# Will this change to a Trainium2 kernel pass its check?

The kernel runs 3 model parts in a row (gemma1b, dsv2, olmo1) on the 8 cores of one Trainium2 chip. It is written with Tile and Bass and kept as a source tree under src/, which a build step joins into one file. The check builds it, runs it in the instruction-level simulator with the race detector on, and compares the outputs with a reference. The source before the change passes.

## The change

~~~diff
--- a/src/common/lanes.py
+++ b/src/common/lanes.py
@@ -9,7 +9,8 @@
     def done(self, inst):
         inst.then_inc(self.sem, 1)
         self.count += 1
-        return Mark(self.sem, self.count)
+        self.last = Mark(self.sem, self.count)
+        return self.last
     def wait(self, *marks):
         want = {}
         for m in flat(marks):
--- a/src/common/stream.py
+++ b/src/common/stream.py
@@ -1,4 +1,6 @@
 from src.common.lanes import Mark
+def tiles(dram, k0, k1, p=128):
+    return dram[p * k0 : p * k1, :].rearrange("(k p) c -> p k c", p=p)
 class Stream:
     def __init__(self, k, depth=16):
         self.k, self.depth, self.count = k, depth, 0
--- a/src/dsv2/fold.py
+++ b/src/dsv2/fold.py
@@ -13,7 +13,7 @@
         sb.put("fold", [128, 384], F32, "D", LAST - 1536)
     dest, raw, n = sb[f"d_{what}"], sb[f"d_{what}_raw"], {"wkv": 192, "wq": 384}[what]
     temp = sb["fold"][:, 0:n]
-    dve.wait(k.m[f"d_{what}_raw"], k.m["gains1"], k.m.get("folded"))
+    dve.wait(k.m.get(f"d_{what}_raw"), k.m.get(("loaded", f"d_{what}_raw")), k.m["gains1"], k.m.get("folded"))
     if j < 7:
         a = ts(dve, temp, raw[:, j + 9, :], g[:, j + 9 : j + 10], ALU.mult)
         dve.wait(a)
@@ -24,7 +24,7 @@
             a = ts(dve, out, src, g[:, j : j + 1], ALU.mult)
     k.m["folded"] = k.m[f"d_{what}"] = a
 def fold_lift(k):
-    k.dve.wait(k.m["d_lift_raw"], k.m["gains1"])
+    k.dve.wait(k.m["loaded", "d_lift"], k.m["gains1"])
     for j in range(4):
         k.m["d_lift"] = ts(k.dve, k.sb["d_lift"][:, j, :], k.sb["d_lift"][:, j, :], k.g["d_c"][:, j : j + 1], ALU.mult)
 def turn_tables(k, bank):
--- a/src/dsv2/inputs.py
+++ b/src/dsv2/inputs.py
@@ -1,32 +1,31 @@
 import concourse.bass as bass
 from src.common.consts import Batch
 from src.common.kit import BF
+from src.common.stream import tiles
 from src.dsv2.config import FF, HIDDEN, PAD
 def load_small(k):
     batch = Batch(k, k.pool, "dsv2_small")
     for name in ("cos", "sin"):
         batch.load(k.sb.tiny(f"d_{name}", [128, 2, 32], BF)[:], k.ins[f"dsv2_{name}"].rearrange("(i p) c -> p i c", p=128))
     k.m["dsv2_small"] = batch.mark()
-def _tiles(k, name):
-    return k.ins[f"dsv2_{name}"].rearrange("(k p) c -> p k c", p=128)
 def load_kv(k, after=()):
-    kv, raw = _tiles(k, "w_kv"), k.sb["d_wkv_raw"]
+    kv, raw = tiles(k.ins["dsv2_w_kv"], 0, 16), k.sb["d_wkv_raw"]
     k.m["d_wkv_raw"] = [k.stream.load(raw[:, :, 0:128], kv[:, :, bass.ds((k.sp_pid // 2) * 128, 128)], after),
                         k.stream.load(raw[:, :, 128:192], kv[:, :, 512:576])]
-def load_queries(k, after=()):
-    k.m["d_wq_raw"] = k.stream.load(k.sb["d_wq_raw"][:], _tiles(k, "w_q"), after)
-    k.m["d_lift_raw"] = k.stream.load(k.sb["d_lift"][:], _tiles(k, "w_lift"))
-def load_wo(k, after=()):
-    k.m["d_wo"] = k.stream.load(k.sb["d_wo"][:], _tiles(k, "w_o"), after)
-def load_up(k, name, part, after):
-    out, tiles = k.sb[f"d_{name}"][:, 0 : 16 * FF].rearrange("p (k c) -> p k c", k=16), slice(8 * part, 8 * part + 8)
-    k.m.setdefault(f"d_{name}", []).append(k.stream.load(out[:, tiles, :], _tiles(k, f"w_{name}")[:, tiles, :], after))
+def load_tiles(k, name, k0, k1, after=()):
+    out = {"w_q": "d_wq_raw", "w_lift": "d_lift", "w_o": "d_wo"}[name]
+    k.m.setdefault(("loaded", out), []).append(k.stream.load(k.sb[out][:, k0:k1, :], tiles(k.ins[f"dsv2_{name}"], k0, k1), after))
+def load_up(k, name, k0, k1, after):
+    out = k.sb[f"d_{name}"][:, FF * k0 : FF * k1].rearrange("p (k c) -> p k c", c=FF)
+    k.m.setdefault(f"d_{name}", []).append(k.stream.load(out, tiles(k.ins[f"dsv2_w_{name}"], k0, k1), after))
 def pad(k, after):
     k.pool.wait(after)
     for name in ("d_gate", "d_up"):
         k.m["d_pad"] = k.pool.done(k.nc.gpsimd.memset(k.sb[name][:, 16 * FF : 16 * FF + PAD], 0.0))
-def load_down(k, after):
-    down, n = k.ins["dsv2_w_down"], HIDDEN[-1][1]
-    k.m["d_down"] = [k.stream.load(k.sb["d_down"][:, 0:5, :], down[0:640, :].rearrange("(k p) c -> p k c", p=128), after),
-                     k.stream.load(k.sb["d_down"][0:n, 5, :], down[640:684, :])]
+def load_down(k, k0, k1, after):
+    down, n, full = k.ins["dsv2_w_down"], HIDDEN[-1][1], min(k1, 5)
+    if k0 < full:
+        k.m.setdefault("d_down", []).append(k.stream.load(k.sb["d_down"][:, k0:full, :], tiles(down, k0, full), after))
+    if k1 == 6:
+        k.m.setdefault("d_down", []).append(k.stream.load(k.sb["d_down"][0:n, 5, :], down[640:684, :], after))
 
--- a/src/dsv2/mlp.py
+++ b/src/dsv2/mlp.py
@@ -25,6 +25,24 @@
     a = k.banks.free[bank] = tt(k.dve, sb["d_b"][0:size, slot, 0:n], k.banks.acc(bank, size, n), sb["r2"][0:size, c0 : c0 + n], ALU.mult)
     k.dve.wait(a, k.m["d_a free", slot])
     k.m["d_s free", slot] = k.m["d_hid", g, j] = tt(k.dve, sb["d_hid"][0:size, j, c0 : c0 + n], sb["d_s"][0:size, slot, 0:n], sb["d_b"][0:size, slot, 0:n], ALU.mult)
+def down_first(k, i, half, bank, on_act):
+    sb, (c0, n) = k.sb, GROUPS[0]
+    y = k.banks.acc(bank, 128, 4 * n).rearrange("p (s t) -> p s t", s=4)
+    k.pe.wait(k.m["d_down"], k.banks.free[bank])
+    for s in range(4):
+        m = 2 * (4 * half + s) + i
+        for j, (_, size) in enumerate(HIDDEN):
+            k.pe.wait(k.m["d_hid", 0, j])
+            t = mm(k, y[:, s, :], sb["d_down"][0:size, j, 128 * m : 128 * m + 128], sb["d_hid"][0:size, j, c0 : c0 + n], j == 0, j == 5,
+                   mark=j == 5)
+    lane, src = k.act if on_act else k.dve, sb["d_y_src0"]
+    lane.wait(t)
+    out = src[:, 4 * half : 4 * half + 4, i, :]
+    k.banks.free[bank] = act_copy(k, out, y) if on_act else copy(k.dve, out, y)
+    k.m["d_y part", half] = k.banks.free[bank]
+    if half:
+        k.m["d_y", 0, i] = k.exchange.scatter(sb["d_y_dst0"][:, :, i, :], src[:, :, i, :], "R p S t -> S p R t",
+                                              after=[k.m["d_y part", 0], k.m["d_y part", 1]])
 def down_tile(k, g, i, s, bank, on_act):
     sb, (c0, n) = k.sb, GROUPS[g]
     src, dst, m = sb[f"d_y_src{g}"], sb[f"d_y_dst{g}"], 2 * s + i
--- a/src/dsv2/out.py
+++ b/src/dsv2/out.py
@@ -5,7 +5,7 @@
 from src.dsv2.config import YT
 def w_o(k, banks, h):
     sb = k.sb
-    k.pe.wait(k.m["d_mix", h], k.m["d_wo"])
+    k.pe.wait(k.m["d_mix", h], k.m["loaded", "d_wo"])
     for m in (0, 1):
         k.pe.wait(k.banks.free[banks[m]] if h == 0 else None)
         for r in range(8):
--- a/src/gemma1b/inputs.py
+++ b/src/gemma1b/inputs.py
@@ -1,6 +1,7 @@
 import numpy as np
 import concourse.bass as bass
 from src.common.consts import NEVER, Batch, inline
+from src.common.stream import tiles
 from src.gemma1b.config import FF, HIDDEN, KT, PAD, WINDOW
 def masks():
     out = []
@@ -8,38 +9,36 @@
         gap = np.arange(p, 384, 2)[:, None] - np.arange(384)[None, :]
         out.append(np.where((gap >= 0) & (gap < WINDOW), 0.0, NEVER))
     return np.stack(out, axis=1)
-def _tiles(k, name):
-    return k.ins[f"gemma1b_{name}"].rearrange("(k p) c -> p k c", p=128)
 def load_x(k):
     x, cols = k.ins["gemma1b_x"].rearrange("(i p) d -> p i d", p=128), [slice(384 * i, 384 * i + 384) for i in range(3)]
     k.m["x"] = [k.stream.load(k.sb["x_tok"][:, :, c], x[:, :, c]) for c in cols]
+    k.m["cos"] = [k.stream.load(k.sb[name][:], k.ins[f"gemma1b_{name}"].rearrange("(i p) d -> p i d", p=128)) for name in ("cos", "sin")]
 def load_qkv(k):
     for name, cols in (("w_k", slice(0, 256)), ("w_q", slice(512, 768)), ("w_v", slice(256, 512))):
-        k.m[name] = k.stream.load(k.sb["w_qkv"][:, :, cols], _tiles(k, name))
+        k.m[name] = k.stream.load(k.sb["w_qkv"][:, :, cols], tiles(k.ins[f"gemma1b_{name}"], 0, KT))
 def load_out(k):
     rows, x48 = k.ins["gemma1b_x"], k.sb["x48"]
     k.m["x48"] = [k.stream.load(x48[0:32, :], rows[bass.ds(k.sp_pid * 32, 32), :]), k.stream.load(x48[32:48, :], rows[bass.ds(k.sp_pid * 16 + 256, 16), :])]
-    k.m["w_o"] = k.stream.load(k.sb["w_o"][:], _tiles(k, "w_o"))
-def hidden(k, name):
-    return k.sb[name][:, 0 : KT * FF].rearrange("p (k c) -> p k c", k=KT)
-def load_mlp(k, name, after=()):
-    if name != "w_down":
-        k.m[name] = k.stream.load(hidden(k, name), _tiles(k, name), after)
-        return
+    k.m["w_o"] = k.stream.load(k.sb["w_o"][:], tiles(k.ins["gemma1b_w_o"], 0, 8))
+def load_up(k, name, k0, k1, after=()):
+    out = k.sb[name][:, FF * k0 : FF * k1].rearrange("p (k c) -> p k c", c=FF)
+    k.m.setdefault(name, []).append(k.stream.load(out, tiles(k.ins[f"gemma1b_{name}"], k0, k1), after))
+def load_down(k, k0, k1, after=()):
     down, n = k.ins["gemma1b_w_down"], HIDDEN[-1][1]
-    k.m["w_down"] = [k.stream.load(k.sb["w_down"][:, 0:6, :], down[0:768, :].rearrange("(k p) c -> p k c", p=128), after),
-                     k.stream.load(k.sb["w_down"][0:n, 6, :], down[768:864, :])]
+    full = min(k1, 6)
+    if k0 < full:
+        k.m.setdefault("w_down", []).append(k.stream.load(k.sb["w_down"][:, k0:full, :], tiles(down, k0, full), after))
+    if k1 == 7:
+        k.m.setdefault("w_down", []).append(k.stream.load(k.sb["w_down"][0:n, 6, :], down[768:864, :], after))
 def pad(k):
     for name in ("w_gate", "w_up"):
         k.m["pad"] = k.pool.done(k.nc.gpsimd.memset(k.sb[name][:, KT * FF : KT * FF + PAD], 0.0))
 def load_small(k):
     sb = k.sb
-    a, c = Batch(k, k.act, "gemma_cos"), Batch(k, k.act, "gemma_own")
-    for name in ("cos", "sin"):
-        a.load(sb[name][:], k.ins[f"gemma1b_{name}"].rearrange("(i p) d -> p i d", p=128))
+    a, c = Batch(k, k.act, "gemma_gains"), Batch(k, k.act, "gemma_own")
     for i, name in enumerate(("g_kn", "g_qn")):
         a.load(sb["head_gains"][0:1, 256 * i : 256 * i + 256], k.ins[f"gemma1b_{name}"].rearrange("(a c) -> a c", a=1))
-    k.m["cos"] = a.mark()
+    k.m["g_n"] = a.mark()
     own, mask = bass.ds(k.act_pid % 2, 1), inline(k, "gemma_mask", masks())
     for name in ("cos", "sin"):
         src, t = k.ins[f"gemma1b_{name}"].rearrange("(i two) d -> i two d", two=2), sb[f"{name}_q"]
--- a/src/gemma1b/mlp.py
+++ b/src/gemma1b/mlp.py
@@ -31,6 +31,7 @@
     lane.wait(t)
     e = k.banks.free[bank] = act_copy(k, out, y) if on_act else copy(k.dve, out, y)
     k.m.setdefault(("y parts", g), []).append(e)
+    k.m[f"y{g} parts"] = k.pe.last
     if m % 3 == 2:
         part = slice(m - 2, m + 1)
         k.m["y", g, m // 3] = k.exchange.scatter(dst[:, :, part, :], src[:, :, part, :], "R p S k t -> S p R k t", after=k.m["y parts", g])
--- a/src/gemma1b/tables.py
+++ b/src/gemma1b/tables.py
@@ -1,7 +1,7 @@
 from src.common.kit import ALU
 from src.common.ops import mm, tt
 def spread_gains(k, bank):
-    k.pe.wait(k.m["cos"], k.m["ones"], k.banks.free[bank])
+    k.pe.wait(k.m["g_n"], k.m["ones"], k.banks.free[bank])
     k.m["head gains"] = mm(k, k.banks.acc(bank, 128, 512), k.sb["ones"][0:1, :], k.sb["head_gains"][0:1, :], True, True, mark=True)
 def build(k, what, bank, part=None):
     sb, dve = k.sb, k.dve
--- a/src/olmo1/attend.py
+++ b/src/olmo1/attend.py
@@ -47,7 +47,7 @@
     k.m["o_new v"] = k.banks.free[new_bank] = tt(k.dve, sb["o_qxk"][:], sb["o_vT"][:], w, ALU.mult)
 def mix(k, first, last, bank):
     sb, out = k.sb, k.banks.acc(bank, 128, PAIRS)
-    k.pe.wait(k.m["o_pT"], k.m["o_v", 0], k.m["o_v", 1], k.m["o_v", 2], k.banks.free[bank] if first == 0 else None)
+    k.pe.wait(k.m["o_pT"], k.m["o_v"], k.banks.free[bank] if first == 0 else None)
     for pair in range(first, last):
         v = sb["o_v0"][:, pair, :] if pair < 64 else sb["o_v1"][:, pair - 64, :]
         t = mm(k, out[:, pair : pair + 1], v, sb["o_pT"][:, pair : pair + 1], True, True, mark=pair == last - 1)
--- a/src/olmo1/inputs.py
+++ b/src/olmo1/inputs.py
@@ -1,13 +1,15 @@
+from src.common.stream import tiles
 from src.olmo1.config import CHUNK
 def load_keys(k, chunk, after):
     h, b = divmod(CHUNK * chunk, 48)
     k.m["keys", chunk] = k.stream.load(k.sb["o_keys"][:, chunk % 2], k.ins["olmo1_k_past"][b : b + CHUNK, h, :, :].rearrange("b s e -> s b e"), after)
-def load_projection(k, i, after):
-    name = "qkv"[i]
-    k.m["o_w raw", i] = k.stream.load(k.sb["o_w"][:, :, 256 * i : 256 * i + 256], k.ins[f"olmo1_w_{name}"].rearrange("(k p) c -> p k c", p=128), after)
+def load_projection(k, i, k0, k1, after):
+    out, name = k.sb["o_w"][:, k0:k1, 256 * i : 256 * i + 256], "qkv"[i]
+    k.m.setdefault(("o_w", i), []).append(k.stream.load(out, tiles(k.ins[f"olmo1_w_{name}"], k0, k1), after))
 def load_values(k, part, after):
-    h, b0, b1, out = ((0, 0, 48, k.sb["o_v0"][:, 0:48, :]), (1, 0, 16, k.sb["o_v0"][:, 48:64, :]), (1, 16, 48, k.sb["o_v1"][:]))[part]
-    k.m["o_v", part] = k.stream.load(out, k.ins["olmo1_v_past"][b0:b1, h, :, :].rearrange("b s e -> s b e"), after)
+    h, b = divmod(CHUNK * part, 48)
+    out = k.sb["o_v0"][:, CHUNK * part : CHUNK * part + CHUNK, :] if part < 4 else k.sb["o_v1"][:, CHUNK * (part - 4) : CHUNK * (part - 3), :]
+    k.m.setdefault("o_v", []).append(k.stream.load(out, k.ins["olmo1_v_past"][b : b + CHUNK, h, :, :].rearrange("b s e -> s b e"), after))
 def load_wo(k, after):
-    k.m["o_wo"] = k.stream.load(k.sb["o_wo"][:], k.ins["olmo1_w_o"].rearrange("(k p) c -> p k c", p=128), after)
+    k.m["o_wo"] = k.stream.load(k.sb["o_wo"][:], tiles(k.ins["olmo1_w_o"], 0, 16), after)
 
--- a/src/olmo1/plan.py
+++ b/src/olmo1/plan.py
@@ -5,7 +5,8 @@
     at = row("C", 0, ("o_v0", [128, 64, 128], BF), ("y1T", [128, 8, 2, 48], BF), ("o_c", [128, 16, 48], BF), ("o_sq", [128, 16, 48], BF),
              ("o_mix", [128, 8, 2, 48], BF))
     assert at <= 22656
-    row("C", 22656, ("o_keys", [128, 2, 16, 128], BF))
+    row("C", 0, ("o_keys", [128, 2, 16, 128], BF))
+    row("D", 30208, ("o_cg", [128, 16, 48], BF))
     at = row("D", 32768, ("o_v1", [128, 32, 128], BF), ("o_qk", [128, 4, 48], BF), ("o_vT", [128, 96], F32), ("o_q", [128, 96], BF),
              ("o_qxk", [128, 96], F32), ("o_s", [128, 96], F32))
     assert at <= 43712
--- a/src/olmo1/project.py
+++ b/src/olmo1/project.py
@@ -1,5 +1,5 @@
 from src.common.kit import ALU, BF, F32
-from src.common.norms import column_sums, over_tiles, squares
+from src.common.norms import column_sums, over_tiles, over_tokens, squares
 from src.common.ops import copy, mm, rsqrt, stt, ts, tt
 def prepare(k):
     sb, dve = k.sb, k.dve
@@ -9,11 +9,6 @@
     dve.wait(a)
     k.m["o_rot"] = stt(dve, sb.tiny("o_rot", [128, 128], BF)[:], k.c["swap128"], k.g["sin"], temp[:], ALU.mult, ALU.add)
     k.m["ones_f"] = k.pool.done(k.nc.gpsimd.memset(sb.tiny("ones_f", [128, 1], F32)[:], 1.0))
-def fold(k, i):
-    k.dve.wait(k.m["o_w raw", i], k.m["gains1"])
-    for j in range(16):
-        w = k.sb["o_w"][:, j, 256 * i : 256 * i + 256]
-        k.m["o_w", i] = ts(k.dve, w, w, k.g["o_a"][:, j : j + 1], ALU.mult)
 def send(k):
     k.m["y1T"] = k.exchange.gather(k.sb["y1T"][:], k.sb["y1b"][:, :, 0:48], "R p m t -> S p R m t", after=[k.m["y1b", 0, 0], k.m["y1b", 0, 1]])
 def center(k, bank):
@@ -21,13 +16,15 @@
     mean, t = column_sums(k, bank, [y[:, j, :] for j in range(16)], sb["over2048"][:], [k.m["y1T"], k.m["over2048"]])
     k.dve.wait(k.m["y1T"], t)
     k.m["o_c"] = k.banks.free[bank] = tt(k.dve, sb["o_c"][:], y, over_tiles(mean, 16), ALU.subtract)
+    k.dve.wait(k.m["o_c"])
+    k.m["o_cg"] = tt(k.dve, sb["o_cg"][:], sb["o_c"][:], over_tokens(k.g["o_a"], 48), ALU.mult)
     k.m["o_sq"] = squares(k, sb["o_c"][:], k.m["o_c"], sb["o_sq"][:])
 def project(k, i, bank):
     out = k.banks.acc(bank, 128, 288).rearrange("p (t b) -> p t b", t=6)
-    k.pe.wait(k.m["o_c"], k.m["o_w", i], k.banks.free[bank] if i == 0 else None)
+    k.pe.wait(k.m["o_cg"], k.m["o_w", i], k.banks.free[bank] if i == 0 else None)
     for part in (2 * i, 2 * i + 1):
         for j in range(16):
-            k.m["o_qkv"] = mm(k, out[:, part, :], k.sb["o_w"][:, j, 128 * part : 128 * part + 128], k.sb["o_c"][:, j, :], j == 0, j == 15, mark=j == 15)
+            k.m["o_qkv"] = mm(k, out[:, part, :], k.sb["o_w"][:, j, 128 * part : 128 * part + 128], k.sb["o_cg"][:, j, :], j == 0, j == 15, mark=j == 15)
 def token_scales(k, bank):
     sb = k.sb
     scale = sb.tiny("o_scale", [128, 48], F32)
--- a/src/schedule.py
+++ b/src/schedule.py
@@ -19,8 +19,8 @@
     act_tables.use(k, "exp")
     inputs.load_qkv(k)
     inputs.load_out(k)
-    inputs.load_mlp(k, "w_gate")
-    inputs.load_mlp(k, "w_up")
+    for k0 in (0, 3, 6):
+        inputs.load_up(k, "w_gate", k0, k0 + 3)
     inputs.pad(k)
     consts.load_second(k)
     d_inputs.load_small(k)
@@ -28,35 +28,37 @@
     consts.turn_gains(k, 0, 7)
     turn_x.turn_tile(k, 0)
     turn_x.turn_tile(k, 1)
-    tables.spread_gains(k, 7)
     for kt in range(2, 9):
         turn_x.turn_tile(k, kt)
         qkv.keys(k, kt - 2)
-        if kt in (3, 5, 7, 8):
-            tables.build(k, "k", 7, (3, 5, 7, 8).index(kt))
-        if kt in (4, 6, 8):
-            turn_x.token_squares(k, (4, 6, 8).index(kt))
+        if kt in (3, 5):
+            turn_x.token_squares(k, (3, 5).index(kt))
+    turn_x.token_squares(k, 2)
     qkv.keys(k, 7)
     qkv.keys(k, 8)
     turn_x.token_scales(k)
     qkv.project(k, "q", 0)
+    tables.spread_gains(k, 1)
+    tables.build(k, "k", 1)
     qkv.rotate(k, "k", 0, 0)
     qkv.project(k, "q", 1)
     qkv.rotate(k, "k", 1, 1)
     qkv.turn_rotated(k, "k", 0, 0)
-    tables.build(k, "q", 7)
+    tables.build(k, "q", 1)
     qkv.project(k, "v", 0)
     qkv.rotate(k, "k", 2, 0)
     qkv.turn_rotated(k, "k", 1, 1)
     qkv.rotate(k, "q", 0, 1)
     qkv.values(k, 0)
     qkv.project(k, "v", 1)
+    inputs.load_up(k, "w_up", 0, 3, k.pe.last)
     qkv.turn_rotated(k, "k", 2, 0)
     qkv.rotate(k, "q", 1, 0)
     qkv.turn_rotated(k, "q", 0, 1)
     attend.scores(k, 0, 2)
     qkv.values(k, 1)
     qkv.project(k, "v", 2)
+    inputs.load_up(k, "w_up", 3, 6, k.pe.last)
     qkv.turn_rotated(k, "q", 1, 0)
     attend.scores(k, 1, 3)
     qkv.values(k, 2)
@@ -65,35 +67,41 @@
     attend.turn_probs(k, 1, 5)
     attend.mix(k, 7)
 def gemma1b_out(k):
-    inputs.load_mlp(k, "w_down", k.m["mix"].ready)
-    d_inputs.load_kv(k, [k.m["kr", "q", 1], k.m["xo"]])
     consts.turn_gains(k, 1, 6)
     fold.turn_tables(k, 7)
+    inputs.load_up(k, "w_up", 6, 9, k.m["mix"])
+    inputs.load_down(k, 0, 3)
     out.w_o(k, 0)
     out.residual(k, 0, 1, 0)
-    d_inputs.load_queries(k, k.m["hT", 0].ready)
     out.residual(k, 1, 6, 0)
     act_tables.use(k, "gelu")
 def gemma1b_mlp(k):
     done = [k.m["x1", 1], k.m["y_attn"]]
-    d_inputs.load_wo(k)
-    for name in ("gate", "up"):
-        for part in (0, 1):
-            d_inputs.load_up(k, name, part, done)
+    paced = (
+        lambda after: (inputs.load_down(k, 3, 7, after),),
+        lambda after: (d_inputs.load_kv(k, [after, k.m["kr", "q", 1], k.m["xo"]]),),
+        lambda after: (d_inputs.load_tiles(k, "w_q", 0, 8, after),),
+        lambda after: (d_inputs.load_tiles(k, "w_q", 8, 16, after),),
+        lambda after: (d_inputs.load_tiles(k, "w_lift", 0, 4, after),),
+        lambda after: (d_inputs.load_tiles(k, "w_o", 0, 16, after),),
+        lambda after: (d_inputs.load_up(k, "gate", 0, 4, [after, *done]),),
+    )
     d_inputs.pad(k, done)
     for j in range(7):
+        paced[j](k.pe.last if j else k.m["hT", 0])
         mlp.up_tile(k, 0, j, ((2, 3)[j % 2], (4, 5)[j % 2]))
-        for i in {1: (0, 1), 2: (2, 3), 3: (4, 5), 4: (6, 7), 5: (8,)}.get(j, ()):
+        for i in {3: (0, 1, 2), 4: (3, 4, 5), 5: (6, 7, 8)}.get(j, ()):
             fold.fold_tile(k, "wkv", i)
-    fold.fold_tile(k, "wq", 0)
     for m in range(9):
         mlp.down_tile(k, 0, m, (6, 7, 0, 1)[m % 4], m % 2 == 1)
-        if m < 8:
-            fold.fold_tile(k, "wq", m + 1)
+        fold.fold_tile(k, "wq", m)
+        if m in (0, 3):
+            d_inputs.load_up(k, "gate", 4 + 4 * (m == 3), 8 + 4 * (m == 3), k.pe.last)
     fold.fold_lift(k)
     for j in range(3):
         mlp.up_tile(k, 1, j, ((2, 3)[j % 2], (4, 5)[j % 2]))
     act_tables.use(k, "exp")
+    d_inputs.load_up(k, "gate", 12, 16, k.m["y", 0, 2])
     finish.finish(k, 0, 1, 6)
     finish.hand_over(k, 7)
     act_tables.use(k, "gelu")
@@ -107,14 +115,14 @@
             o_inputs.load_keys(k, n // 2 + 2, k.m["keys read", n // 2])
 def dsv2_attention(k):
     k.m["kT free"] = [k.m["hid", 1, 6]]
-    for chunk in (0, 1):
-        o_inputs.load_keys(k, chunk, [k.m["folded"]])
     project.latents(k, 0)
     for part, bank in ((2, 1), (0, 2), (1, 3)):
         project.query_tile(k, part, bank)
     project.rotate_queries(k, 4)
     for m in range(9):
         mlp.down_tile(k, 1, m, (5, 6, 7)[m % 3], m % 2 == 1)
+    for k0 in (0, 4, 8, 12):
+        d_inputs.load_up(k, "up", k0, k0 + 4, k.m["kvT"])
     lift.latent_squares(k)
     lift.keys(k, 0, 0)
     lift.keys(k, 1, 1)
@@ -126,75 +134,81 @@
     lift.scale_keys(k, 1, 1)
     d_attend.scores(k, 0, 6)
     d_attend.scores(k, 1, 7)
-    turn_keys(k, 0, 1)
+    finish.finish(k, 1, 4, 5)
     for h in (0, 1):
         d_attend.turn_probs(k, h, h)
         d_attend.mix(k, h, 2 + h)
-    turn_keys(k, 2, 3)
-    finish.finish(k, 1, 0, 1)
     finish.rows(k, 0, (6, 7))
     finish.rows(k, 1, (0, 1))
+    d_inputs.load_down(k, 0, 2, [k.m["folded"], k.m["d_mix", 1]])
     d_out.w_o(k, (2, 3), 0)
     d_out.w_o(k, (2, 3), 1)
     d_out.residual(k, 0, 2)
     d_out.residual(k, 1, 3)
     d_out.send_sums(k, 6)
-    turn_keys(k, 4, 5, 6, 7)
     o_project.prepare(k)
 def dsv2_mlp_first(k):
+    d_inputs.load_down(k, 2, 4, k.m["xg", 1])
+    d_inputs.load_down(k, 4, 6, ())
+    o_w_free = [k.m["y", 1, 2].read, k.m["y0_rows", 1].read, k.m["y1 parts"]]
+    for k0 in (0, 8):
+        o_inputs.load_projection(k, 0, k0, k0 + 8, o_w_free)
     d_out.token_scales(k, 5)
     act_tables.use(k, "silu")
     for j in range(6):
         d_mlp.gate(k, 0, j, j % 2)
         d_mlp.up(k, 0, j, 2 + j % 2)
-        if j < 4:
-            turn_keys(k, 8 + j)
-    d_inputs.load_down(k, k.m["keys read", 5])
-    for i in (0, 1):
-        for s in range(8):
-            d_mlp.down_tile(k, 0, i, s, 4 + s % 4, s % 2 == 1)
+    for i in (0, 1):
+        for half in (0, 1):
+            d_mlp.down_first(k, i, half, 4 + 2 * i + half, half == 1)
 def dsv2_rest_and_olmo1(k):
     gate = lambda j: d_mlp.gate(k, 1, j, j % 2)
     up = lambda j: d_mlp.up(k, 1, j, 2 + j % 2)
-    after = [k.m["y", 1, 2].read, k.m["y0_rows", 1].read]
-    for i in range(3):
-        o_inputs.load_projection(k, i, after)
-    o_inputs.load_values(k, 0, ())
-    o_inputs.load_values(k, 1, ())
-    o_inputs.load_values(k, 2, ())
-    o_inputs.load_wo(k, ())
+    act_tables.use(k, "silu")
     gate(0), up(0)
     for i in (0, 1):
         d_mlp.finish(k, 0, i, 7)
     o_project.send(k)
+    act_tables.use(k, "exp")
+    for i in (1, 2):
+        for k0 in (0, 8):
+            o_inputs.load_projection(k, i, k0, k0 + 8, k.m["y1T"])
+    for c in (0, 1):
+        o_inputs.load_keys(k, c, k.m["d_y", 0, 1])
     gate(1), up(1)
-    act_tables.use(k, "exp")
     o_project.center(k, 4)
-    for i in range(3):
-        o_project.fold(k, i)
     gate(2)
     for i in range(3):
         o_project.project(k, i, 5)
     o_project.token_scales(k, 4)
+    turn_keys(k, 0, 1, 2, 3)
     up(2)
     o_project.rotate(k, 6, 5)
     gate(3)
+    turn_keys(k, 4, 5, 6, 7)
+    up(3)
+    turn_keys(k, 8, 9, 10, 11)
+    for part in (2, 3, 4, 5, 0, 1):
+        o_inputs.load_values(k, part, k.m["keys read", 5] if part == 0 else ())
+    o_inputs.load_wo(k, ())
+    gate(4)
     o_attend.scores(k, 0, 96, 4)
-    up(3)
+    up(4)
     o_attend.turn_scores(k, 4, 5, 6)
-    gate(4)
+    gate(5)
     o_attend.softmax(k, 5, 6)
-    up(4)
-    act_tables.use(k, "silu")
-    o_attend.turn_probs(k, 7, 6)
-    o_attend.mix(k, 0, 96, 4)
-    gate(5), up(5)
-    act_tables.use(k, "exp")
-    o_out.w_o(k, 4)
-    o_out.rows(k, 5)
+    up(5)
     for i in (0, 1):
         for s in range(8):
-            d_mlp.down_tile(k, 1, i, s, (0, 1, 2, 3, 6)[s % 5], s % 2 == 1)
+            d_mlp.down_tile(k, 1, i, s, (0, 1, 2, 3)[s % 4], s % 2 == 1)
+            if (i, s) == (0, 0):
+                o_attend.turn_probs(k, 7, 6)
+            if (i, s) == (0, 3):
+                o_attend.mix(k, 0, 96, 4)
+            if (i, s) == (1, 2):
+                o_out.w_o(k, 4)
+            if (i, s) == (1, 4):
+                o_out.rows(k, 5)
     for i in (0, 1):
         d_mlp.finish(k, 1, i, 7)
         rows.rows(k, i, i)
~~~

## Review

The diff moves o_keys from offset 22656 to offset 0 of row C, on top of the first half of o_v0, and places the new o_cg at offset 30208 of row D. Which tiles does each plan place in rows C and D, and at which offsets?

~~~text
$ grep -rnE 'row\(|sb\.put\(|def row|LAST|at <=|def (put|tiny)' src
src/olmo1/plan.py:4:    row("B", 0, ("o_kT", [128, 96, 128], BF), ("o_w", [128, 16, 768], BF))
src/olmo1/plan.py:5:    at = row("C", 0, ("o_v0", [128, 64, 128], BF), ("y1T", [128, 8, 2, 48], BF), ("o_c", [128, 16, 48], BF), ("o_sq", [128, 16, 48], BF),
src/olmo1/plan.py:7:    assert at <= 22656
src/olmo1/plan.py:8:    row("C", 22656, ("o_keys", [128, 2, 16, 128], BF))
src/olmo1/plan.py:9:    at = row("D", 32768, ("o_v1", [128, 32, 128], BF), ("o_qk", [128, 4, 48], BF), ("o_vT", [128, 96], F32), ("o_q", [128, 96], BF),
src/olmo1/plan.py:11:    assert at <= 43712
src/olmo1/plan.py:12:    row("D", 62176 - 8192, ("o_wo", [128, 16, 256], BF))
src/olmo1/plan.py:13:    row("D", 31744, ("o_e", [96, 128], F32), ("o_p", [96, 128], BF), ("o_pT", [128, 96], BF))
src/olmo1/out.py:12:def rows(k, bank):
src/gemma1b/plan.py:5:    row("A", 0, ("x_tok", [128, 3, 1152], BF), ("xT", [128, 9, 384], BF), ("w_qkv", [128, 9, 768], BF), ("w_o", [128, 8, 1152], BF))
src/gemma1b/plan.py:6:    row("B", 0, ("w_gate", [128, KT * FF + PAD], BF), ("w_up", [128, KT * FF + PAD], BF), ("w_down", [128, 7, 1152], BF))
src/gemma1b/plan.py:7:    row("C", 22656, ("junk", [128, 3, 1152], BF), ("x48", [48, 1152], BF))
src/gemma1b/plan.py:8:    at = row("D", 0, ("mask", [128, 2, 384], BF), ("cos", [128, 3, 128], BF), ("sin", [128, 3, 128], BF),
src/gemma1b/plan.py:13:    at = row("D", at, ("mix_src", [128, 8, 2, 24], BF), ("mix", [128, 8, 2, 24], BF), ("cos_q", [128, 2, 128], BF),
src/gemma1b/plan.py:15:    assert at <= 32768
src/gemma1b/plan.py:16:    at = row("D", 32768, ("xo", [128, 9, 48], BF), ("nsq", [128, 9, 48], BF), ("yg", [128, 9, 48], F32),
src/gemma1b/plan.py:19:    assert at <= 43712
src/gemma1b/plan.py:20:    row("D", 29824, ("y0_tok1", [16, 1152], BF))
src/gemma1b/plan.py:21:    at = row("D", 0, ("hT0", [128, 8, 9, 32], BF), ("hT1", [128, 8, 9, 16], BF), ("act1", [128, 2, 256], BF), ("hid", [128, 7, 384], BF))
src/gemma1b/plan.py:22:    at = row("D", at, ("y_src0", [128, 8, 9, 32], BF), ("y_dst0", [128, 8, 9, 32], BF), ("y_src1", [128, 8, 9, 16], BF),
src/gemma1b/plan.py:24:    assert at <= 29824
src/gemma1b/finish.py:21:def rows(k, g, banks):
src/common/arena.py:10:    def put(self, name, shape, dtype, zone, at):
src/common/arena.py:19:    def tiny(self, name, shape, dtype):
src/common/arena.py:25:    def row(self, zone, at, *items):
src/common/ops.py:27:def rowmax(k, out, a):
src/common/softmax.py:3:def row_softmax(k, name, parts, ready, scale):
src/dsv2/rows.py:2:def rows(k, m, bank):
src/dsv2/plan.py:5:    row("C", 0, ("d_wq", [128, 9, 384], BF), ("d_wkv", [128, 9, 192], BF), ("d_lift", [128, 4, 512], BF), ("d_wo", [128, 16, 256], BF),
src/dsv2/plan.py:7:    row("C", 27264, ("d_wq_raw", [128, 16, 384], BF), ("d_wkv_raw", [128, 16, 192], BF))
src/dsv2/plan.py:8:    row("A", 0, ("d_gate", [128, 16 * FF + PAD], BF), ("d_up", [128, 16 * FF + PAD], BF))
src/dsv2/plan.py:9:    row("D", 43712, ("yT", [128, 8, 9, 32], BF), ("r", [128, 8, 32], F32), ("kvT", [128, 8, 2, 128], BF), ("kv_src", [128, 2, 128], BF),
src/dsv2/plan.py:13:    row("D", 0, ("lat_sq", [128, 4, 256], BF), ("lat_r", [128, 256], F32), ("d_v", [128, 2, 256], BF), ("d_prob", [128, 2, 384], F32),
src/dsv2/plan.py:15:    row("D", 13312, ("d_mix", [128, 8, 2, 256], BF))
src/dsv2/plan.py:16:    row("D", 25600, ("xg_src", [128, 2, 256], BF))
src/dsv2/plan.py:17:    row("D", 27136, ("x2", [128, 2, 256], F32))
src/dsv2/plan.py:18:    row("D", 0, ("xg", [128, 8, 2, 256], BF), ("r2", [128, 256], F32), ("d_a", [128, 2, 256], F32), ("d_s", [128, 2, 256], BF),
src/dsv2/plan.py:20:    row("D", 43712, ("d_y_dst0", [128, 8, 2, 48], BF), ("d_y_dst1", [128, 8, 2, 208], BF), ("y1b", [128, 2, 256], BF),
src/dsv2/fold.py:3:LAST = 62176
src/dsv2/fold.py:13:        sb.put("fold", [128, 384], F32, "D", LAST - 1536)
(41 lines in all)
~~~

Listed: 40 of the 41 lines, with o_keys at C 22656, o_v1 at D 32768 and o_e at D 31744; the continuation lines of several rows were cut off. Which dsv2 tiles reach D 30208 or C 0 to 8192, and where do the rows of dsv2/plan.py end?

~~~text
$ cat -n src/dsv2/plan.py | sed -n '1,30p'
1	from src.common.kit import BF, F32
2	from src.dsv2.config import FF, PAD
3	def place(k):
4	    row = k.sb.row
5	    row("C", 0, ("d_wq", [128, 9, 384], BF), ("d_wkv", [128, 9, 192], BF), ("d_lift", [128, 4, 512], BF), ("d_wo", [128, 16, 256], BF),
6	        ("d_down", [128, 6, 2048], BF))
7	    row("C", 27264, ("d_wq_raw", [128, 16, 384], BF), ("d_wkv_raw", [128, 16, 192], BF))
8	    row("A", 0, ("d_gate", [128, 16 * FF + PAD], BF), ("d_up", [128, 16 * FF + PAD], BF))
9	    row("D", 43712, ("yT", [128, 8, 9, 32], BF), ("r", [128, 8, 32], F32), ("kvT", [128, 8, 2, 128], BF), ("kv_src", [128, 2, 128], BF),
10	        ("qn", [128, 2, 256], BF), ("q_raw", [128, 256], BF), ("q_rot", [128, 256], BF), ("d_t1", [128, 256], F32),
11	        ("d_t2", [128, 256], F32), ("d_cosT", [128, 256], BF), ("d_sinT", [128, 256], BF), ("d_mix_src", [128, 2, 256], BF),
12	        ("k_rot", [128, 256], BF), ("kn", [128, 2, 256], BF))
13	    row("D", 0, ("lat_sq", [128, 4, 256], BF), ("lat_r", [128, 256], F32), ("d_v", [128, 2, 256], BF), ("d_prob", [128, 2, 384], F32),
14	        ("d_probn", [128, 2, 384], BF), ("d_probT", [128, 2, 384], BF), ("x2_sq", [128, 2, 256], BF))
15	    row("D", 13312, ("d_mix", [128, 8, 2, 256], BF))
16	    row("D", 25600, ("xg_src", [128, 2, 256], BF))
17	    row("D", 27136, ("x2", [128, 2, 256], F32))
18	    row("D", 0, ("xg", [128, 8, 2, 256], BF), ("r2", [128, 256], F32), ("d_a", [128, 2, 256], F32), ("d_s", [128, 2, 256], BF),
19	        ("d_b", [128, 2, 256], BF), ("d_hid", [128, 6, 256], BF), ("d_y_src0", [128, 8, 2, 48], BF), ("d_y_src1", [128, 8, 2, 208], BF))
20	    row("D", 43712, ("d_y_dst0", [128, 8, 2, 48], BF), ("d_y_dst1", [128, 8, 2, 208], BF), ("y1b", [128, 2, 256], BF),
21	        ("y1_tok", [128, 2, 256], BF))
~~~

Row D 30208 to 31744 now holds the new o_cg, and C 0 to 8192 the moved o_keys, by the diff. In the unchanged schedule.py, which calls stand around turn_keys?

~~~text
$ cat -n src/schedule.py | sed -n '92,170p'
92	            fold.fold_tile(k, "wq", m + 1)
93	    fold.fold_lift(k)
94	    for j in range(3):
95	        mlp.up_tile(k, 1, j, ((2, 3)[j % 2], (4, 5)[j % 2]))
96	    act_tables.use(k, "exp")
97	    finish.finish(k, 0, 1, 6)
98	    finish.hand_over(k, 7)
99	    act_tables.use(k, "gelu")
100	    for j in range(3, 7):
101	        mlp.up_tile(k, 1, j, ((2, 3)[j % 2], (4, 5)[j % 2]))
102	    act_tables.use(k, "exp")
103	def turn_keys(k, *halves):
104	    for n in halves:
105	        o_keys.turn_half(k, n // 2, n % 2, (4, 5)[n % 2], n % 2 == 1)
106	        if n % 2 and n // 2 < 4:
107	            o_inputs.load_keys(k, n // 2 + 2, k.m["keys read", n // 2])
108	def dsv2_attention(k):
109	    k.m["kT free"] = [k.m["hid", 1, 6]]
110	    for chunk in (0, 1):
111	        o_inputs.load_keys(k, chunk, [k.m["folded"]])
112	    project.latents(k, 0)
113	    for part, bank in ((2, 1), (0, 2), (1, 3)):
114	        project.query_tile(k, part, bank)
115	    project.rotate_queries(k, 4)
116	    for m in range(9):
117	        mlp.down_tile(k, 1, m, (5, 6, 7)[m % 3], m % 2 == 1)
118	    lift.latent_squares(k)
119	    lift.keys(k, 0, 0)
120	    lift.keys(k, 1, 1)
121	    lift.latent_scales(k, 2)
122	    project.rotate_keys(k, 4)
123	    lift.values(k, 0, 3)
124	    lift.values(k, 1, 5)
125	    lift.scale_keys(k, 0, 0)
126	    lift.scale_keys(k, 1, 1)
127	    d_attend.scores(k, 0, 6)
128	    d_attend.scores(k, 1, 7)
129	    turn_keys(k, 0, 1)
130	    for h in (0, 1):
131	        d_attend.turn_probs(k, h, h)
132	        d_attend.mix(k, h, 2 + h)
133	    turn_keys(k, 2, 3)
134	    finish.finish(k, 1, 0, 1)
135	    finish.rows(k, 0, (6, 7))
136	    finish.rows(k, 1, (0, 1))
137	    d_out.w_o(k, (2, 3), 0)
138	    d_out.w_o(k, (2, 3), 1)
139	    d_out.residual(k, 0, 2)
140	    d_out.residual(k, 1, 3)
141	    d_out.send_sums(k, 6)
142	    turn_keys(k, 4, 5, 6, 7)
143	    o_project.prepare(k)
144	def dsv2_mlp_first(k):
145	    d_out.token_scales(k, 5)
146	    act_tables.use(k, "silu")
147	    for j in range(6):
148	        d_mlp.gate(k, 0, j, j % 2)
149	        d_mlp.up(k, 0, j, 2 + j % 2)
150	        if j < 4:
151	            turn_keys(k, 8 + j)
152	    d_inputs.load_down(k, k.m["keys read", 5])
153	    for i in (0, 1):
154	        for s in range(8):
155	            d_mlp.down_tile(k, 0, i, s, 4 + s % 4, s % 2 == 1)
156	def dsv2_rest_and_olmo1(k):
157	    gate = lambda j: d_mlp.gate(k, 1, j, j % 2)
158	    up = lambda j: d_mlp.up(k, 1, j, 2 + j % 2)
159	    after = [k.m["y", 1, 2].read, k.m["y0_rows", 1].read]
160	    for i in range(3):
161	        o_inputs.load_projection(k, i, after)
162	    o_inputs.load_values(k, 0, ())
163	    o_inputs.load_values(k, 1, ())
164	    o_inputs.load_values(k, 2, ())
165	    o_inputs.load_wo(k, ())
166	    gate(0), up(0)
167	    for i in (0, 1):
168	        d_mlp.finish(k, 0, i, 7)
169	    o_project.send(k)
170	    gate(1), up(1)
~~~

Printed: turn_keys gives turn_half banks 4 and 5 (105), while the diff puts turn_keys(0..3) between project on bank 5, token_scales on bank 4 and rotate(k, 6, 5). Hazards: bank 5 overwritten before rotate; C 0 to 8192 under d_wq, d_wkv and o_v0; d_down over raw tiles. When does project.py release bank 5?

~~~text
$ cat -n src/olmo1/project.py | sed -n '17,62p'
17	def send(k):
18	    k.m["y1T"] = k.exchange.gather(k.sb["y1T"][:], k.sb["y1b"][:, :, 0:48], "R p m t -> S p R m t", after=[k.m["y1b", 0, 0], k.m["y1b", 0, 1]])
19	def center(k, bank):
20	    sb, y = k.sb, k.sb["y1T"][:].rearrange("p r m t -> p (r m) t")
21	    mean, t = column_sums(k, bank, [y[:, j, :] for j in range(16)], sb["over2048"][:], [k.m["y1T"], k.m["over2048"]])
22	    k.dve.wait(k.m["y1T"], t)
23	    k.m["o_c"] = k.banks.free[bank] = tt(k.dve, sb["o_c"][:], y, over_tiles(mean, 16), ALU.subtract)
24	    k.m["o_sq"] = squares(k, sb["o_c"][:], k.m["o_c"], sb["o_sq"][:])
25	def project(k, i, bank):
26	    out = k.banks.acc(bank, 128, 288).rearrange("p (t b) -> p t b", t=6)
27	    k.pe.wait(k.m["o_c"], k.m["o_w", i], k.banks.free[bank] if i == 0 else None)
28	    for part in (2 * i, 2 * i + 1):
29	        for j in range(16):
30	            k.m["o_qkv"] = mm(k, out[:, part, :], k.sb["o_w"][:, j, 128 * part : 128 * part + 128], k.sb["o_c"][:, j, :], j == 0, j == 15, mark=j == 15)
31	def token_scales(k, bank):
32	    sb = k.sb
33	    scale = sb.tiny("o_scale", [128, 48], F32)
34	    var, t = column_sums(k, bank, [sb["o_sq"][:, j, :] for j in range(16)], sb["over2048"][:], [k.m["o_sq"]])
35	    k.act.wait(t)
36	    k.m["o_scale"] = k.banks.free[bank] = rsqrt(k, scale[:], scale[:], var, 1.0, sb["eps"][:])
37	def rotate(k, bank, qkv_bank):
38	    sb, dve = k.sb, k.dve
39	    qkv = k.banks.acc(qkv_bank, 128, 288).rearrange("p (t b) -> p t b", t=6)
40	    dve.wait(k.m["o_qkv"], k.m["o_scale"])
41	    a = tt(dve, sb["o_qk"][:], qkv[:, 0:4, :], over_tiles(sb["o_scale"][:], 4), ALU.mult)
42	    k.m["o_vT"] = k.banks.free[qkv_bank] = tt(dve, sb["o_vT"][:].rearrange("p (h b) -> p h b", h=2), qkv[:, 4:6, :], over_tiles(sb["o_scale"][:], 2), ALU.mult)
43	    k.pe.wait(a, k.m["o_rot"], k.banks.free[bank])
44	    rot = k.banks.acc(bank, 128, 192)
45	    t = mm(k, rot, sb["o_rot"][:], sb["o_qk"][:].rearrange("p a b -> p (a b)"), True, True, mark=True)
46	    dve.wait(t)
47	    k.m["o_q"] = copy(dve, sb["o_q"][:], rot[:, 0:96])
48	    dve.wait(k.m["o_q"])
49	    k.m["o_qxk"] = k.banks.free[bank] = tt(dve, sb["o_qxk"][:], sb["o_q"][:], rot[:, 96:192], ALU.mult)
~~~

Bank 5 holds the output of project until rotate, and turn_keys with banks 4 and 5 (schedule.py 105) moves between them by the diff. Which free mark does turn_half wait on, and what does it write in the bank and in o_kT?

~~~text
$ cat -n src/olmo1/keys.py | sed -n '1,20p'
1	from src.common.ops import act_copy, copy, turn
2	from src.olmo1.config import CHUNK
3	def turn_half(k, chunk, part, bank, on_act):
4	    sb = k.sb
5	    k.pe.wait(k.m["keys", chunk], k.banks.free[bank])
6	    for i in range(8):
7	        t = turn(k, k.banks.turn(bank, 128, 128, 128 * i), sb["o_keys"][:, chunk % 2, 8 * part + i, :], k.c["ident"], mark=i == 7)
8	    k.m["keys read", chunk] = t
9	    pair = CHUNK * chunk + 8 * part
10	    out, src = sb["o_kT"][:, pair : pair + 8, :].rearrange("p a s -> p (a s)"), k.banks.turn(bank, 128, 1024)
11	    lane = k.act if on_act else k.dve
12	    lane.wait(t, k.m["kT free"])
13	    e = k.banks.free[bank] = act_copy(k, out, src) if on_act else copy(k.dve, out, src)
14	    k.m.setdefault("o_kT", []).append(e)
~~~

project.py sets free[5] only at line 42, in rotate; keys.py:5 waits on free[bank] and rewrites the bank, so halves 1 and 3 likely overwrite the unread sums. How do the banks map to PSUM, and is each a tensor of its own?

~~~text
$ grep -rnE 'class Banks|def acc|def turn|psum|alloc_|[^.]banks\b.*=|self\.free|class Lane|tile_pool|TileContext|tile_critical' src
src/olmo1/attend.py:8:def turn_scores(k, s_bank, bank, new_bank):
src/olmo1/attend.py:37:def turn_probs(k, bank, new_bank):
src/olmo1/keys.py:3:def turn_half(k, chunk, part, bank, on_act):
src/main.py:24:    with tc.tile_critical(name="first"):
src/main.py:30:    with tc.tile_critical(name="second", done=done):
src/gemma1b/mlp.py:18:    k.banks.free[banks[1]] = k.m["act1 free", slot] = k.m["hid", g, j] = e
src/gemma1b/turn_x.py:5:def turn_tile(k, kt):
src/gemma1b/attend.py:13:def turn_probs(k, a, bank):
src/gemma1b/qkv.py:49:def turn_rotated(k, what, i, slot):
src/schedule.py:103:def turn_keys(k, *halves):
src/common/finished.py:3:        self.k, self.sem = k, k.tc.alloc_semaphore("finished")
src/common/arena.py:9:        nc.alloc_sbuf_tensor("arena", [128, sum(size for _, size in ZONES.values()) // 2], mybir.dt.bfloat16)
src/common/arena.py:17:        self.tensors[name] = self.nc.alloc_sbuf_tensor_at(name, list(shape), dtype, offset=BASE + start + at)
src/common/banks.py:2:class Banks:
src/common/banks.py:4:        self.f32 = [nc.alloc_psum_tensor(f"bank{b}", [128, 512], mybir.dt.float32) for b in range(8)]
src/common/banks.py:6:        self.free = [None] * 8
src/common/banks.py:7:    def acc(self, b, n, cols, first=0):
src/common/banks.py:9:    def turn(self, b, n, cols, first=0):
src/common/stream.py:5:        self.ring = [k.tc.alloc_semaphore(f"stream{i}") for i in range(depth)]
src/common/lanes.py:4:class Lane:
src/common/lanes.py:7:        self.sem = tc.alloc_semaphore(f"lane_{name}")
src/common/consts.py:27:        self.lane, self.sem, self.count = lane, k.tc.alloc_semaphore(name), 0
src/common/consts.py:59:def turn_gains(k, group, bank):
src/common/ops.py:5:def turn(k, out, in_, ident, mark=False):
src/common/exchange.py:9:        arrived, read = self.k.tc.alloc_semaphore(f"arrived{n}"), self.k.tc.alloc_semaphore(f"read{n}")
src/dsv2/fold.py:30:def turn_tables(k, bank):
src/dsv2/fold.py:42:    from_psum = lambda name, at: k.act.done(k.nc.scalar.copy(k.sb[name][:], k.banks.turn(bank, 128, 256, at)))
src/dsv2/fold.py:43:    from_psum("d_cosT", 0)
src/dsv2/fold.py:44:    k.m["d_tables"] = k.banks.free[bank] = from_psum("d_sinT", 256)
src/dsv2/attend.py:14:def turn_probs(k, h, bank):
src/dsv2/out.py:10:        k.pe.wait(k.banks.free[banks[m]] if h == 0 else None)
~~~

keys.py:13 publishes free[bank] after the copy, and project.py:27 reads it only for i of 0. Which lines in the whole of src/ set or wait on banks.free, so that a later mark for bank 5 could cover the sums of project?

~~~text
$ grep -rnE 'banks\.free' src
src/olmo1/project.py:23:    k.m["o_c"] = k.banks.free[bank] = tt(k.dve, sb["o_c"][:], y, over_tiles(mean, 16), ALU.subtract)
src/olmo1/project.py:27:    k.pe.wait(k.m["o_c"], k.m["o_w", i], k.banks.free[bank] if i == 0 else None)
src/olmo1/project.py:36:    k.m["o_scale"] = k.banks.free[bank] = rsqrt(k, scale[:], scale[:], var, 1.0, sb["eps"][:])
src/olmo1/project.py:42:    k.m["o_vT"] = k.banks.free[qkv_bank] = tt(dve, sb["o_vT"][:].rearrange("p (h b) -> p h b", h=2), qkv[:, 4:6, :], over_tiles(sb["o_scale"][:], 2), ALU.mult)
src/olmo1/project.py:43:    k.pe.wait(a, k.m["o_rot"], k.banks.free[bank])
src/olmo1/project.py:49:    k.m["o_qxk"] = k.banks.free[bank] = tt(dve, sb["o_qxk"][:], sb["o_q"][:], rot[:, 96:192], ALU.mult)
src/olmo1/attend.py:5:    k.pe.wait(k.m["o_q"], k.m["o_kT"], k.banks.free[bank] if first == 0 else None)
src/olmo1/attend.py:11:    a = k.banks.free[s_bank] = copy(k.dve, sb["o_s"][:], k.banks.acc(s_bank, 128, PAIRS))
src/olmo1/attend.py:12:    k.pe.wait(k.m["o_qxk"], k.m["ones_f"], k.banks.free[new_bank])
src/olmo1/attend.py:14:    k.pe.wait(a, k.m["ident_f"], k.banks.free[bank])
src/olmo1/attend.py:29:    k.banks.free[bank] = k.banks.free[new_bank] = a
src/olmo1/attend.py:39:    k.pe.wait(k.m["o_p"], k.banks.free[bank])
src/olmo1/attend.py:42:    k.m["o_pT"] = k.banks.free[bank] = copy(k.dve, sb["o_pT"][:], k.banks.turn(bank, 128, PAIRS))
src/olmo1/attend.py:43:    k.pe.wait(k.m["o_w_new"], k.banks.free[new_bank])
src/olmo1/attend.py:47:    k.m["o_new v"] = k.banks.free[new_bank] = tt(k.dve, sb["o_qxk"][:], sb["o_vT"][:], w, ALU.mult)
src/olmo1/attend.py:50:    k.pe.wait(k.m["o_pT"], k.m["o_v", 0], k.m["o_v", 1], k.m["o_v", 2], k.banks.free[bank] if first == 0 else None)
src/olmo1/attend.py:56:        a = k.banks.free[bank] = tt(k.dve, sb["o_q"][:], out, sb["o_qxk"][:], ALU.add)
src/olmo1/out.py:5:    k.pe.wait(k.m["o_mix"], k.m["o_wo"], k.banks.free[bank])
src/olmo1/out.py:11:    k.m["y2b"] = k.banks.free[bank] = tt(k.dve, y2[:], out, sb["y1b"][:, :, 0:48], ALU.add)
src/olmo1/out.py:14:    k.pe.wait(k.m["y2b"], k.banks.free[bank])
src/olmo1/out.py:18:    a = k.banks.free[bank] = copy(k.dve, tok[:], k.banks.turn(bank, 48, 256))
src/olmo1/keys.py:5:    k.pe.wait(k.m["keys", chunk], k.banks.free[bank])
src/olmo1/keys.py:13:    e = k.banks.free[bank] = act_copy(k, out, src) if on_act else copy(k.dve, out, src)
src/gemma1b/tables.py:4:    k.pe.wait(k.m["cos"], k.m["ones"], k.banks.free[bank])
src/gemma1b/tables.py:18:    k.banks.free[bank] = k.m["table", what]
src/gemma1b/mlp.py:9:        pe.wait(k.m["hT", g], k.m[w], k.m["pad"], k.banks.free[bank])
src/gemma1b/mlp.py:15:            a = k.banks.free[bank] = activate(k, sb["act1"][0:size, slot, 0:cols], k.banks.acc(bank, size, cols), ACT.Gelu_apprx_tanh)
src/gemma1b/mlp.py:18:    k.banks.free[banks[1]] = k.m["act1 free", slot] = k.m["hid", g, j] = e
src/gemma1b/mlp.py:24:    pe.wait(k.m["w_down"], k.banks.free[bank])
src/gemma1b/mlp.py:32:    e = k.banks.free[bank] = act_copy(k, out, y) if on_act else copy(k.dve, out, y)
src/gemma1b/mlp.py:41:        k.pe.wait(k.m["y", g, c], k.banks.free[bank])
src/gemma1b/turn_x.py:7:    k.pe.wait(k.m["x"][kt // 3], k.m["consts"], k.banks.free[b])
src/gemma1b/turn_x.py:14:    k.banks.free[b] = e
src/gemma1b/turn_x.py:39:    k.pe.wait(k.m["x48"], k.m["consts"], k.banks.free[bank])
src/gemma1b/turn_x.py:43:    k.m["xo"] = k.banks.free[bank] = copy(k.dve, k.sb["xo"][:], k.banks.turn(bank, 128, 432).rearrange("p (k t) -> p k t", k=KT))
src/gemma1b/finish.py:10:    k.banks.free[bank], a = after_norm(k, g, y, ready, k.g["g_m2"], sum_bank)
src/gemma1b/finish.py:26:        k.pe.wait(k.banks.free[b])
src/gemma1b/finish.py:30:        e = k.banks.free[b] = act_copy(k, sb[f"y0_tok{g}"][:, 128 * k0 : 128 * k1], k.banks.turn(b, n, 128 * (k1 - k0)))
src/gemma1b/attend.py:7:    k.pe.wait(k.m["kT"], k.m["qT"][a], k.m["own"], k.banks.free[bank])
src/gemma1b/attend.py:12:    k.m["prob", a], k.banks.free[bank] = row_softmax(k, f"g{a}", [(s, sb["prob"][0:n, a, :], sb["probn"][0:n, a, :])], t, SCALE)
(92 lines in all)
~~~

In the printed lines free[5] is set by rotate (project.py:42) and not by project. The banks are eight f32 PSUM tensors (banks.py:4). Does banks.turn address the same bytes as banks.acc, or a second tensor beside them?

~~~text
$ cat -n src/common/banks.py | sed -n '1,14p'
1	from concourse import mybir
2	class Banks:
3	    def __init__(self, nc):
4	        self.f32 = [nc.alloc_psum_tensor(f"bank{b}", [128, 512], mybir.dt.float32) for b in range(8)]
5	        self.bf16 = [t.bitcast(mybir.dt.bfloat16) for t in self.f32]
6	        self.free = [None] * 8
7	    def acc(self, b, n, cols, first=0):
8	        return self.f32[b][0:n, first : first + cols]
9	    def turn(self, b, n, cols, first=0):
10	        return self.bf16[b][0:n, first : first + cols]
~~~

Next to the bank question stands the order itself: project.py and keys.py reach the engines through the waits of k.pe, k.dve and k.act, and done. Does a Lane wait on its own engine and only for listed marks, or does it add any wait of its own?

~~~text
$ cat -n src/common/lanes.py | sed -n '1,40p'
1	class Mark:
2	    def __init__(self, sem, value):
3	        self.sem, self.value = sem, value
4	class Lane:
5	    def __init__(self, tc, eng, name):
6	        self.eng, self.name = eng, name
7	        self.sem = tc.alloc_semaphore(f"lane_{name}")
8	        self.count, self.seen = 0, {}
9	    def done(self, inst):
10	        inst.then_inc(self.sem, 1)
11	        self.count += 1
12	        return Mark(self.sem, self.count)
13	    def wait(self, *marks):
14	        want = {}
15	        for m in flat(marks):
16	            if m.value > max(want.get(id(m.sem), (0,))[0], self.seen.get(id(m.sem), 0)):
17	                want[id(m.sem)] = (m.value, m.sem)
18	        for key, (value, sem) in want.items():
19	            self.eng.wait_ge(sem, value)
20	            self.seen[key] = value
21	def flat(marks):
22	    for m in marks:
23	        if m is None:
24	            continue
25	        if isinstance(m, (list, tuple)):
26	            yield from flat(m)
27	        else:
28	            yield m
~~~

The race between the PE write of bank 5 and the DVE read in rotate and the reading of another tensor's bytes are both possible outcomes. Which lines of the libraries name the race and the stale read?

~~~text
$ grep -rnE '[Rr]ace.?detect|data race|DataRace|uninitiali[sz]ed|stale|RaceCondition|detect_race' lib/concourse
(library or docs, not printed)
~~~

lanes.py:13-20 adds no wait of its own, and banks.py:5 makes turn a bitcast of the acc bytes. rotate then overwrites free[5], losing the ACT mark of half 3 before half 5 writes bank 5. Do gate and up give PE or DVE a wait on ACT after half 3, or order rotate after half 3?

~~~text
$ cat -n src/dsv2/mlp.py | sed -n '1,40p'
1	from src.common.kit import ACT, ALU
2	from src.common.ops import act_copy, activate, copy, mm, tt
3	from src.dsv2.config import FF, GROUPS, HIDDEN
4	ORDER = [2 * r + m for m in (0, 1) for r in range(8)]
5	def _half(k, g, j, w, bank):
6	    c0, n = GROUPS[g]
7	    h0 = HIDDEN[j][0]
8	    k.pe.wait(k.m["d_pad"], k.m[w], k.banks.free[bank])
9	    for i, kt in enumerate(ORDER):
10	        k.pe.wait(k.m["xg", kt % 2])
11	        t = mm(k, k.banks.acc(bank, 128, n), k.sb[w][:, FF * kt + h0 : FF * kt + h0 + 128], k.sb["xg"][:, kt // 2, kt % 2, c0 : c0 + n],
12	               i == 0, i == 15, mark=i == 15)
13	    return t
14	def gate(k, g, j, bank):
15	    sb, (c0, n), size, slot = k.sb, GROUPS[g], HIDDEN[j][1], j % 2
16	    t = _half(k, g, j, "d_gate", bank)
17	    k.dve.wait(t, k.m["r2"], k.m.get(("d_a free", slot)))
18	    a = k.banks.free[bank] = tt(k.dve, sb["d_a"][0:size, slot, 0:n], k.banks.acc(bank, size, n), sb["r2"][0:size, c0 : c0 + n], ALU.mult)
19	    k.act.wait(a, k.m.get(("d_s free", slot)))
20	    k.m["d_a free", slot] = activate(k, sb["d_s"][0:size, slot, 0:n], sb["d_a"][0:size, slot, 0:n], ACT.Silu)
21	def up(k, g, j, bank):
22	    sb, (c0, n), size, slot = k.sb, GROUPS[g], HIDDEN[j][1], j % 2
23	    t = _half(k, g, j, "d_up", bank)
24	    k.dve.wait(t, k.m.get(("d_s free", slot)))
25	    a = k.banks.free[bank] = tt(k.dve, sb["d_b"][0:size, slot, 0:n], k.banks.acc(bank, size, n), sb["r2"][0:size, c0 : c0 + n], ALU.mult)
26	    k.dve.wait(a, k.m["d_a free", slot])
27	    k.m["d_s free", slot] = k.m["d_hid", g, j] = tt(k.dve, sb["d_hid"][0:size, j, c0 : c0 + n], sb["d_s"][0:size, slot, 0:n], sb["d_b"][0:size, slot, 0:n], ALU.mult)
28	def down_tile(k, g, i, s, bank, on_act):
29	    sb, (c0, n) = k.sb, GROUPS[g]
30	    src, dst, m = sb[f"d_y_src{g}"], sb[f"d_y_dst{g}"], 2 * s + i
31	    k.pe.wait(k.m["d_down"], k.banks.free[bank])
32	    for j, (_, size) in enumerate(HIDDEN):
33	        k.pe.wait(k.m["d_hid", g, j])
34	        t = mm(k, k.banks.acc(bank, 128, n), sb["d_down"][0:size, j, 128 * m : 128 * m + 128], sb["d_hid"][0:size, j, c0 : c0 + n],
35	               j == 0, j == 5, mark=j == 5)
36	    lane = k.act if on_act else k.dve
37	    lane.wait(t)
38	    out, y = src[:, s, i, :], k.banks.acc(bank, 128, n)
39	    e = k.banks.free[bank] = act_copy(k, out, y) if on_act else copy(k.dve, out, y)
40	    k.m.setdefault(("d_y parts", g), []).append(e)
~~~

mlp.py:24 makes DVE wait for up, which PE runs after half 3, so rotate reads after the overwrite; no printed line makes PE wait for the ACT copy of half 3 before half 5. Does the docs text describe the race detector as judging by semaphore order, or only by overlap in time?

~~~text
$ grep -rnE '[Rr]ace (detector|detection|condition)|[Dd]ata race|happens.before|vector clock|orders? them' docs
(library or docs, not printed)
~~~

The docs (memories/02-psum.md line 206) answer: in the simulator, two engines that touch the same PSUM bank in the same quadrant with no order between them raise an error, whichever bytes they use. Left to learn: does the run report bank 5 as a race before any comparison of values, and do the unclosed hazards stay quiet?

## Verdict

1. The diff puts turn_keys(0, 1, 2, 3) between project on bank 5 and rotate(k, 6, 5). schedule.py:105 sends odd halves to bank 5, copied by ACT; previously halves 0 to 7 were turned in dsv2_attention and halves 8 to 11 in dsv2_mlp_first.
2. project.py:25-30 publishes no free mark, and rotate releases bank 5 at line 42. keys.py:5 therefore passes on an older mark, and halves 1 and 3 overwrite the unread sums; banks.py:5 makes both views the same bytes.
3. up(2) makes DVE wait for PE (mlp.py:24) after half 3, so rotate reads after the overwrite: values would be wrong.
4. rotate then replaces free[5], the ACT mark of half 3, with its own DVE mark. Between half 3 and half 5 the printed lines give PE no ACT mark to wait for. The ACT marks that they give DVE there come from gate(2), gate(1) and token_scales (o_scale, project.py:36 and 40), and all precede half 3. The ACT read of half 3 and the PE write of half 5 are unordered, as are that ACT read and the DVE reads of bank 5 in rotate.
5. The detector likely raises this first, before outputs are compared.
6. Open: o_keys at C 0, o_cg at D 30208, d_down over d_wq_raw, and stream order; the code deciding these was not all read, and they weigh less than bank 5.

Forecast: data race.

## The check

~~~text
tile_stack_gemma1b_dsv2_olmo1.py: 42 modules, 1476 lines
E   concourse.bass_interp.WorkerRaceCondition: Worker process crashed during simulation: 1 (exit code 1), 2 (exit code 1), 3 (exit code 1), 4 (exit code 1), 5 (exit code 1), 6 (exit code 1), 7 (exit code 1), 8 (exit code 1)
E   Worker 1 raised bass_rust.PsumBankConflict: PSUM bank conflict (core 0): DVE READ(bank5) and the earlier Activation READ(bank5) both use PSUM bank 5, partitions 0-31, and nothing orders them: the earlier instruction is Activation instruction #122 and engine DVE is only synchronized with Activation instructions through #121. Two engines may not access one 2048-byte PSUM bank within the same 32-partition quadrant at the same time, reads included and whether or not their bytes overlap (here partitions 0-127 on Activation and 0-127 on DVE): the bank is one single-ported RAM per partition and the hardware does not arbitrate. On trn2 the NEFF runs to completion and NRT reports TRAINIUM_NC_ERROR_TYPE_PSUM_COLLISION (NRT_EXEC_COMPLETED_WITH_ERR, code 1004), a colliding read can return corrupted data and a colliding Activation or DVE write is mostly dropped; measured for every pairing of a PE write, an Activation read or write and a DVE read or write in one block, clean across quadrants and across banks. Order the two with a semaphore wait, or put them on different banks. (neuron-cc's sch
E   Prior Instruction I-2736 : ACT Activation wait:S[lane_pe]>=184 out=[dt.bfloat16@timed_kernel/o_kT_188_set+3072:[[12288, 128], [1, 1024]]] in=[dt.bfloat16@bank5_set:[[1024, 128], [1, 1024]], 0, 1, 0] func=ActivationFunctionType.Copy  update:S[lane_act]++1 layer=timed_kernel
E   Current Instruction I-2762 : DVE TensorTensor wait:S[lane_act]>=110 out=[dt.bfloat16@timed_kernel/o_qk_198_set:[[192, 128], [1, 192]]] in=[dt.float32@bank5_set:[[512, 128], [1, 192]], dt.float32@timed_kernel/o_scale_2667_set:[[48, 128], [0, 4], [1, 48]]] op=AluOpType.mult  update:S[lane_dve]++1 layer=timed_kernel
E   Prior READ AP: PhysicalAccessPattern(ap=[[1024, 128], [1, 1024]], offset=0, dtype=dt.bfloat16, dynamic_ap_info=None, memref='bank5', memsetref='bank5_set', shape_register=None, bass_ap=None)
E   Current READ AP: PhysicalAccessPattern(ap=[[512, 128], [1, 192]], offset=0, dtype=dt.float32, dynamic_ap_info=None, memref='bank5', memsetref='bank5_set', shape_register=None, bass_ap=None)
E   Prior Instruction Traceback:
E     File "test_sim_stack_gemma1b_dsv2_olmo1.py", line 1161, in test_tile_stack_gemma1b_dsv2_olmo1
E       _rtest()
E     File "test_sim_stack_gemma1b_dsv2_olmo1.py", line 867, in test_tile_stack_gemma1b_dsv2_olmo1
E       _ret = tile_stack_gemma1b_dsv2_olmo1_kernel(tc, ins, outs)
E     File "src/main.py:31, in tile_stack_gemma1b_dsv2_olmo1_kernel
E       schedule__second(k)
E     File "src/schedule.py:224, in schedule__second
E       schedule__dsv2_rest_and_olmo1(k)
E     File "src/schedule.py:184, in schedule__dsv2_rest_and_olmo1
E       schedule__turn_keys(k, 0, 1, 2, 3)
E     File "src/schedule.py:113, in schedule__turn_keys
E       olmo1_keys__turn_half(k, n // 2, n % 2, (4, 5)[n % 2], n % 2 == 1)
E     File "src/olmo1/keys.py:13, in olmo1_keys__turn_half
E       e = k.banks.free[bank] = common_ops__act_copy(k, out, src) if on_act else common_ops__copy(k.dve, out, src)
E     File "src/common/ops.py:12, in common_ops__act_copy
E       return common_ops__activate(k, out, in_, common_kit__ACT.Copy, scale=scale)
E     File "src/common/ops.py:10, in common_ops__activate
E       return k.act.done(k.nc.scalar.activation(out, in_, func, scale=scale, accum_out=accum, **kw))
E   Current Instruction Traceback:
E     File "test_sim_stack_gemma1b_dsv2_olmo1.py", line 1161, in test_tile_stack_gemma1b_dsv2_olmo1
E       _rtest()
E     File "test_sim_stack_gemma1b_dsv2_olmo1.py", line 867, in test_tile_stack_gemma1b_dsv2_olmo1
E       _ret = tile_stack_gemma1b_dsv2_olmo1_kernel(tc, ins, outs)
E     File "src/main.py:31, in tile_stack_gemma1b_dsv2_olmo1_kernel
E       schedule__second(k)
E     File "src/schedule.py:224, in schedule__second
E       schedule__dsv2_rest_and_olmo1(k)
E     File "src/schedule.py:186, in schedule__dsv2_rest_and_olmo1
E       olmo1_project__rotate(k, 6, 5)
E     File "src/olmo1/project.py:38, in olmo1_project__rotate
E       a = common_ops__tt(dve, sb["o_qk"][:], qkv[:, 0:4, :], common_norms__over_tiles(sb["o_scale"][:], 4), common_kit__ALU.mult)
E     File "src/common/ops.py:14, in common_ops__tt
E       return lane.done(lane.eng.tensor_tensor(out=out, in0=a, in1=b, op=op))
E   (The other workers' errors are in this exception's `raised`, and on stderr.)
1 failed
~~~

## Finding the cause

The run names the DVE read in rotate and the ACT copy of half 3, both on bank 5, in schedule.py 184 and 186. To choose the smallest cure: which banks do the calls of the changed dsv2_rest_and_olmo1 use between project and rotate, and is another bank idle?

~~~text
$ cat -n src/schedule.py | sed -n '146,225p'
146	    d_out.residual(k, 0, 2)
147	    d_out.residual(k, 1, 3)
148	    d_out.send_sums(k, 6)
149	    o_project.prepare(k)
150	def dsv2_mlp_first(k):
151	    d_inputs.load_down(k, 2, 4, k.m["xg", 1])
152	    d_inputs.load_down(k, 4, 6, ())
153	    o_w_free = [k.m["y", 1, 2].read, k.m["y0_rows", 1].read, k.m["y1 parts"]]
154	    for k0 in (0, 8):
155	        o_inputs.load_projection(k, 0, k0, k0 + 8, o_w_free)
156	    d_out.token_scales(k, 5)
157	    act_tables.use(k, "silu")
158	    for j in range(6):
159	        d_mlp.gate(k, 0, j, j % 2)
160	        d_mlp.up(k, 0, j, 2 + j % 2)
161	    for i in (0, 1):
162	        for half in (0, 1):
163	            d_mlp.down_first(k, i, half, 4 + 2 * i + half, half == 1)
164	def dsv2_rest_and_olmo1(k):
165	    gate = lambda j: d_mlp.gate(k, 1, j, j % 2)
166	    up = lambda j: d_mlp.up(k, 1, j, 2 + j % 2)
167	    act_tables.use(k, "silu")
168	    gate(0), up(0)
169	    for i in (0, 1):
170	        d_mlp.finish(k, 0, i, 7)
171	    o_project.send(k)
172	    act_tables.use(k, "exp")
173	    for i in (1, 2):
174	        for k0 in (0, 8):
175	            o_inputs.load_projection(k, i, k0, k0 + 8, k.m["y1T"])
176	    for c in (0, 1):
177	        o_inputs.load_keys(k, c, k.m["d_y", 0, 1])
178	    gate(1), up(1)
179	    o_project.center(k, 4)
180	    gate(2)
181	    for i in range(3):
182	        o_project.project(k, i, 5)
183	    o_project.token_scales(k, 4)
184	    turn_keys(k, 0, 1, 2, 3)
185	    up(2)
186	    o_project.rotate(k, 6, 5)
187	    gate(3)
188	    turn_keys(k, 4, 5, 6, 7)
189	    up(3)
190	    turn_keys(k, 8, 9, 10, 11)
191	    for part in (2, 3, 4, 5, 0, 1):
192	        o_inputs.load_values(k, part, k.m["keys read", 5] if part == 0 else ())
193	    o_inputs.load_wo(k, ())
194	    gate(4)
195	    o_attend.scores(k, 0, 96, 4)
196	    up(4)
197	    o_attend.turn_scores(k, 4, 5, 6)
198	    gate(5)
199	    o_attend.softmax(k, 5, 6)
200	    up(5)
201	    for i in (0, 1):
202	        for s in range(8):
203	            d_mlp.down_tile(k, 1, i, s, (0, 1, 2, 3)[s % 4], s % 2 == 1)
204	            if (i, s) == (0, 0):
205	                o_attend.turn_probs(k, 7, 6)
206	            if (i, s) == (0, 3):
207	                o_attend.mix(k, 0, 96, 4)
208	            if (i, s) == (1, 2):
209	                o_out.w_o(k, 4)
210	            if (i, s) == (1, 4):
211	                o_out.rows(k, 5)
212	    for i in (0, 1):
213	        d_mlp.finish(k, 1, i, 7)
214	        rows.rows(k, i, i)
215	def first(k):
216	    gemma1b_attention(k)
217	    gemma1b_out(k)
218	    gemma1b_mlp(k)
219	    dsv2_attention(k)
220	    k.pool.wait(k.m["y0_rows", 0], k.m["y0_rows", 1])
221	def second(k):
222	    k.pool.wait(k.exchange.all_read)
223	    dsv2_mlp_first(k)
224	    dsv2_rest_and_olmo1(k)
225	    k.pool.wait(k.m["y1_rows", 0], k.m["y1_rows", 1], k.m["y2_rows"], k.exchange.all_read)
~~~

Bank 7 is handed to d_mlp.finish before the projections (schedule.py before the change, line 168). Do the lines in src/dsv2 that touch banks.free show that finish waits for its bank and releases it?

~~~text
$ grep -rnE 'banks\.free|def (finish|rows)|bank\b.*column_sums|column_sums\(' src/dsv2/mlp.py
8:    k.pe.wait(k.m["d_pad"], k.m[w], k.banks.free[bank])
18:    a = k.banks.free[bank] = tt(k.dve, sb["d_a"][0:size, slot, 0:n], k.banks.acc(bank, size, n), sb["r2"][0:size, c0 : c0 + n], ALU.mult)
25:    a = k.banks.free[bank] = tt(k.dve, sb["d_b"][0:size, slot, 0:n], k.banks.acc(bank, size, n), sb["r2"][0:size, c0 : c0 + n], ALU.mult)
31:    k.pe.wait(k.m["d_down"], k.banks.free[bank])
41:    k.banks.free[bank] = act_copy(k, out, y) if on_act else copy(k.dve, out, y)
42:    k.m["d_y part", half] = k.banks.free[bank]
49:    k.pe.wait(k.m["d_down"], k.banks.free[bank])
57:    e = k.banks.free[bank] = act_copy(k, out, y) if on_act else copy(k.dve, out, y)
61:def finish(k, g, i, bank):
64:    k.pe.wait(k.m["d_y", g, i], k.banks.free[bank])
68:    k.m["y1b", g, i] = k.banks.free[bank] = tt(k.dve, sb["y1b"][:, i, c0 : c0 + n], y, sb["x2"][:, i, c0 : c0 + n], ALU.add)
~~~

project.py:21 and 34 pass a bank to column_sums, whose body is not printed. Do the lines of src/common show that column_sums waits on the free mark of its bank, as the banks 4 and 7 would need?

~~~text
$ grep -rnE 'banks\.|def column_sums|pe\.wait' src/common
src/common/finished.py:12:        return {(self.sem, len(self.lanes)): [t[:] for t in (*(k.sb[n] for n in sorted(k.sb.used)), *k.banks.f32, *outs)]}
src/common/warm.py:3:    k.pe.wait(k.m["ones"], k.banks.free[bank])
src/common/warm.py:6:        t = mm(k, k.banks.acc(bank, 128, 512), ones, ones.unsqueeze(1).to_broadcast([128, 4, 128]), True, True, mark=_ == n - 1)
src/common/warm.py:7:    k.banks.free[bank] = t
src/common/consts.py:62:    k.pe.wait(k.m["consts"], k.m[("consts", "consts2")[group]], k.banks.free[bank])
src/common/consts.py:63:    t = turn(k, k.banks.turn(bank, 128, rows), raw[:], k.c["ident"][0:rows, 0:rows], mark=True)
src/common/consts.py:66:    src = k.banks.turn(bank, 128, rows)
src/common/consts.py:71:    k.m[f"gains{group}"], k.banks.free[bank], at = m, m, 0
src/common/norms.py:7:def column_sums(k, bank, pieces, ones, ready, first=0):
src/common/norms.py:9:    out = k.banks.acc(bank, 128, n, first)
src/common/norms.py:10:    k.pe.wait(ready, k.banks.free[bank])
src/common/norms.py:22:    c = k.banks.free[bank] = rsqrt(k, scale, scale, sums, 1.0 / dim, k.sb["eps"][:])
~~~

norms.py:10 waits on its bank's free mark, and d_mlp.finish does so at mlp.py:64 and releases the bank at 68. In schedule.py no call between finish at 170 and turn_probs at 205 names bank 7. Does the check pass with the projected sums in bank 7?

The message names two reads of bank 5: the ACT copy of a key half (keys.py:13, from turn_keys at schedule.py:184) and the DVE multiply in rotate (project.py:38 in the changed source, schedule.py:186). The change moved turn_keys(0, 1, 2, 3) between project(k, i, 5) and rotate(k, 6, 5), and turn_keys sends odd halves to bank 5. project sets no free mark; rotate sets the one for bank 5 only at the second multiply (project.py:42 before the change). So turn_half (keys.py:5) takes bank 5 while the sums for q, k and v are unread, and halves 1 and 3 overwrite them. DVE waits for the PE of up(2), not for the ACT copy of half 3: by the message DVE is synchronized with Activation instructions only through #121, while that copy is #122, so the reads collide.

~~~diff
--- a/src/schedule.py
+++ b/src/schedule.py
@@ -179,11 +179,11 @@
     o_project.center(k, 4)
     gate(2)
     for i in range(3):
-        o_project.project(k, i, 5)
+        o_project.project(k, i, 7)
     o_project.token_scales(k, 4)
     turn_keys(k, 0, 1, 2, 3)
     up(2)
-    o_project.rotate(k, 6, 5)
+    o_project.rotate(k, 6, 7)
     gate(3)
     turn_keys(k, 4, 5, 6, 7)
     up(3)
~~~

The check likely passes. With the sums in bank 7, the key halves keep banks 4 and 5 and their marks stay in one chain, and turn_probs waits for bank 7 through the mark that rotate sets. A later fault remains possible.

~~~text
tile_stack_gemma1b_dsv2_olmo1.py: 42 modules, 1476 lines
Relative error of output 0 in the simulator: 4.914e-03
Relative error of output 1 in the simulator: 6.593e-03
Relative error of output 2 in the simulator: 7.537e-03
1 passed
~~~

The fix was run again with one part left out at a time (lines of the changed kernel):
- src/schedule.py:182: needed; without it: E   AssertionError: relative error 8.349415e+26 > 2e-2 in output 2
- src/schedule.py:186: needed; without it: E   concourse.bass_interp.WorkerRaceCondition: Worker process crashed during simulation: 1 (exit code 1), 2 (exit code 1), 3 (exit code 1), 4 (exit code 1), 5 (exit code 1), 6 (exit code 1), 7 (exit c

## Why

In the changed src/schedule.py, turn_keys stands between project(k, i, 5) and rotate(k, 6, 5). project sets no free mark, so turn_half (keys.py:5) takes bank 5 while rotate has still to read the sums. The run stopped with PsumBankConflict on two reads of bank 5: the ACT copy of half 3 (Activation instruction #122) and the DVE multiply in rotate (project.py:38), DVE being synchronized with Activation only through #121. That halves 1 and 3 overwrite the sums follows from the lines; no run isolates it. With project and rotate both on bank 7 the check passed; with either call left on bank 5 it failed.

Before the change and in the version that passed, no call between project and rotate used the bank holding the sums; in the change as given turn_half did.

Read before the verdict: src/dsv2/plan.py:1-30, src/schedule.py:92-170, src/olmo1/project.py:17-62, src/olmo1/keys.py:1-20, src/common/banks.py:1-14, src/common/lanes.py:1-40, src/dsv2/mlp.py:1-40.
